# Will this change to a Trainium2 kernel pass its check?

The kernel runs 3 model parts in a row (fnetl, yuan, dsdec) on the 8 cores of one Trainium2 chip. It is written with Tile and Bass and kept as a source tree under src/, which a build step joins into one file. The check builds it, runs it in the instruction-level simulator with the race detector on, and compares the outputs with a reference. The source before the change passes.

## The change

~~~diff
--- a/src/fnetl/fold.py
+++ b/src/fnetl/fold.py
@@ -1,38 +1,31 @@
 import concourse.bass as bass
 from src.common import norms, tables
-from src.common.kinds import ALU, F32, P
+from src.common.kinds import ACT, ALU, F32, P
 from src.common.layout import cols
 from src.common.matmul import chain
-from src.fnetl.config import COLS, D, EPS, HALF, KT, NC, NT
+from src.fnetl.config import COLS, D, EPS, HALF, KT, NT
 def weights(ctx):
-    nc, w, upg, minus, consts = ctx.nc, ctx["f_up"], ctx["f_upg"], ctx["f_minus"], ctx.consts
+    nc, w, upg, consts = ctx.nc, ctx["f_up"], ctx["f_upg"], ctx.consts
     for k in range(KT):
         nc.vector.tensor_scalar(upg[:, k, :], w[:, k // 2, k % 2, :], consts.column("fnetl_g_a0", k), None, ALU.mult)
     nc.vector.tensor_copy(ctx["f_beta"][:].rearrange("p (c m) -> p c m", m=2), consts.tiles("fnetl_b_a0", KT))
-    sums = ctx.bank("colsum", [P, NC], F32)
-    chain(ctx, sums[:], [(consts.ones, upg[:, k, :]) for k in range(KT)])
-    nc.gpsimd.memset(minus[:], 0.0)
-    for row in (0, 32, 64):
-        nc.vector.tensor_scalar(minus[row : row + 1, :], sums[row : row + 1, :], -1.0, None, ALU.mult)
-    rest = minus[64:65, :]
-    nc.vector.scalar_tensor_tensor(rest, sums[64:65, :], -1.0, rest, ALU.mult, ALU.subtract)
-    bias = ctx.bank("bias", [P, NT], F32)
+    ps = ctx.bank("fold", [P, 2, NT], F32)
     for n in range(NT):
-        chain(ctx, bias[:, n : n + 1], [(cols(w[:, k // 2, k % 2, :], n), ctx["f_beta"][:, k : k + 1]) for k in range(KT)])
+        chain(ctx, ps[:, 0, n : n + 1], [(cols(w[:, k // 2, k % 2, :], n), ctx["f_beta"][:, k : k + 1]) for k in range(KT)])
+        chain(ctx, ps[:, 1, n : n + 1], [(cols(upg[:, k, :], n), consts.ones[:, :1]) for k in range(KT)])
     out = ctx["f_bias"][:].rearrange("p (c m) -> p c m", m=2)
-    nc.vector.tensor_tensor(out, bias[:].rearrange("p (c m) -> p c m", m=2), consts.tiles("fnetl_b_m0up", NT), ALU.add)
+    nc.vector.tensor_tensor(out, ps[:, 0].rearrange("p (c m) -> p c m", m=2), consts.tiles("fnetl_b_m0up", NT), ALU.add)
+    nc.vector.tensor_copy(ctx["f_colsum"][:], ps[:, 1])
 def stats(ctx):
-    nc, got, mean, rstd, tmp, mean3 = ctx.nc, ctx["f_sumsg"], ctx["f_mean"], ctx["f_rstd"], ctx["f_tmp"], ctx["f_mean3"]
+    nc, got, rstd, shift, tmp = ctx.nc, ctx["f_sumsg"], ctx["f_rstd"], ctx["f_shift"], ctx["f_tmp"]
     for par in (1, 0):
         first, second = (ctx.bank(n, [P, COLS], F32, "side") for n in ("s1", "s2"))
         for i, ps in enumerate((first, second)):
             nc.tensor.matmul(ps[:], lhsT=ctx["f_eight"][:], rhs=got[:, par, i, :], start=True, stop=True)
-        nc.vector.tensor_scalar(mean[:, par], first[:], 1.0 / D, None, ALU.mult)
-        nc.vector.tensor_tensor(tmp[:, par], mean[:, par], mean[:, par], ALU.mult)
+        nc.scalar.activation(tmp[:, par], first[:], ACT.Square, scale=1.0 / D)
         nc.vector.scalar_tensor_tensor(tmp[:, par], second[:], 1.0 / D, tmp[:, par], ALU.mult, ALU.subtract)
         norms.rsqrt(ctx, rstd[:, par], tmp[:, par], EPS)
-        nc.vector.tensor_copy(mean3[:, par, :], mean[:96, par])
-        nc.vector.tensor_tensor(mean3[32:64, par, :], mean[32:64, par], mean3[32:64, par, :], ALU.subtract)
+        nc.vector.scalar_tensor_tensor(shift[:, par], first[:], -1.0 / D, rstd[:, par], ALU.mult, ALU.mult)
     tables.use(ctx, tables.GELU)
 def residual(ctx):
     nc, consts = ctx.nc, ctx.consts
@@ -41,8 +34,8 @@
         own = bass.ds(ctx.me * HALF, HALF)
         def over(t):
             return t[:, par, own][:, None, :].to_broadcast([P, KT, HALF])
-        nc.vector.tensor_tensor(c[:], ctx[f"f_xg{par}"][:, :, own], over(ctx["f_mean"]), ALU.subtract)
-        nc.vector.tensor_tensor(c[:], c[:], over(ctx["f_rstd"]), ALU.mult)
+        nc.vector.tensor_tensor(c[:], ctx[f"f_xg{par}"][:, :, own], over(ctx["f_rstd"]), ALU.mult)
+        nc.vector.tensor_tensor(c[:], c[:], over(ctx["f_shift"]), ALU.add)
         nc.vector.tensor_tensor(four(c), four(c), consts.wide("fnetl_g_a0", KT, c), ALU.mult)
         nc.vector.tensor_tensor(four(c), four(c), consts.wide("fnetl_b_a0", KT, c), ALU.add)
         nc.vector.tensor_tensor(four(out), four(c), consts.wide("fnetl_b_m0down", KT, c), ALU.add)
--- a/src/fnetl/mix_time.py
+++ b/src/fnetl/mix_time.py
@@ -19,24 +19,28 @@
                 ctx.nc.tensor.transpose(ps[64 * i : 64 * i + 64, at : at + n], half, ident[:n, :n])
     evac.copy(ctx.nc, ctx[f"f_{name}T"][:, t, :], ps[:], "vector" if t % 2 else "scalar")
 def run(ctx):
-    nc, a, x = ctx.nc, ctx["f_a"], ctx["f_xT"]
-    for name in ("cos", "sin"):
+    a, cuts = ctx["f_a"], {par: slice(COLS * (1 - par), COLS * (1 - par) + COLS) for par in (1, 0)}
+    banks = {par: ctx.bank("y", [P, COLS], F32) for par in (1, 0)}
+    for i, name in enumerate(("cos", "sin")):
         for t in range(TT):
             turn(ctx, name, t)
+        for par in (1, 0):
+            pairs = [(a[:, t, i, :], ctx[f"f_{name}T"][:, t, cuts[par]]) for t in range(TT)]
+            chain(ctx, banks[par][:], pairs, start=i == 0, stop=i == 1)
+            if i:
+                finish(ctx, par, banks[par])
     for par in (1, 0):
-        ps, v = ctx.bank("y", [P, COLS], F32), ctx[f"f_v{par}"]
-        cut = slice(COLS * (1 - par), COLS * (1 - par) + COLS)
-        chain(ctx, ps[:], [(a[:, t, i, :], ctx[f"f_{n}T"][:, t, cut]) for i, n in enumerate(("cos", "sin")) for t in range(TT)])
-        own = x[:, bass.ds(ctx.me, 1)].rearrange("p o t n -> p (o t) n")
-        nc.vector.tensor_tensor(
-            v[:, :256].rearrange("p (t n) -> p t n", t=2), ps[:, :256].rearrange("p (t n) -> p t n", t=2), own[:, par:4:2, :], ALU.add
-        )
-        nc.vector.tensor_tensor(v[:, 256:], ps[:, 256:], own[:, 4, 64 * par : 64 * par + 64], ALU.add)
-        ctx.exchange.gather(f"f_xg{par}", v[:])
-        nc.vector.tensor_tensor(ctx[f"f_vq{par}"][:], v[:], v[:], ALU.mult)
-        for i, src in enumerate((v, ctx[f"f_vq{par}"])):
+        for i, src in enumerate((ctx[f"f_v{par}"], ctx[f"f_vq{par}"])):
             row = ctx.bank("sums", [1, COLS], F32)
-            nc.tensor.matmul(row[:], lhsT=ctx.consts.ones[:, :1], rhs=src[:], start=True, stop=True)
-            nc.scalar.copy(ctx["f_sums"][:, par, i, :], row[:])
+            ctx.nc.tensor.matmul(row[:], lhsT=ctx.consts.ones[:, :1], rhs=src[:], start=True, stop=True)
+            ctx.nc.scalar.copy(ctx["f_sums"][:, par, i, :], row[:])
     ctx.exchange.meet("f_sumsg", ctx["f_sums"][:])
+def finish(ctx, par, ps):
+    nc, v = ctx.nc, ctx[f"f_v{par}"]
+    own = ctx["f_xT"][:, bass.ds(ctx.me, 1)].rearrange("p o t n -> p (o t) n")
+    two = "p (t n) -> p t n"
+    nc.vector.tensor_tensor(v[:, :256].rearrange(two, t=2), ps[:, :256].rearrange(two, t=2), own[:, par:4:2, :], ALU.add)
+    nc.vector.tensor_tensor(v[:, 256:], ps[:, 256:], own[:, 4, 64 * par : 64 * par + 64], ALU.add)
+    ctx.exchange.gather(f"f_xg{par}", v[:])
+    nc.vector.tensor_tensor(ctx[f"f_vq{par}"][:], v[:], v[:], ALU.mult)
 
--- a/src/fnetl/mlp.py
+++ b/src/fnetl/mlp.py
@@ -8,7 +8,7 @@
     banks = []
     for n in range(NT):
         ps = ctx.bank("up", [P, COLS], F32)
-        chain(ctx, ps[:], [(cols(ctx["f_upg"][:, k, :], n), xg[:, k, :]) for k in range(KT)], stop=False)
+        chain(ctx, ps[:], [(cols(ctx["f_upg"][:, k, :], n), xg[:, k, :]) for k in range(KT)])
         banks.append(ps)
         if not stats:
             finish(ctx, par, n, ps, pre, hid)
@@ -18,9 +18,10 @@
             finish(ctx, par, n, ps, pre, hid)
 def finish(ctx, par, n, ps, pre, hid):
     nc = ctx.nc
-    nc.tensor.matmul(ps[:], lhsT=cols(ctx["f_minus"], n), rhs=ctx["f_mean3"][:, par, :], start=False, stop=True)
-    nc.vector.tensor_tensor(pre[:, n % 2, :], ps[:], ctx["f_rstd"][:, par], ALU.mult)
-    nc.scalar.activation(hid[:, n, :], pre[:, n % 2, :], ACT.Gelu_apprx_tanh, bias=ctx["f_bias"][:, n : n + 1])
+    out = pre[:, n % 2, :]
+    nc.vector.tensor_tensor(out, ps[:], ctx["f_rstd"][:, par], ALU.mult)
+    nc.vector.scalar_tensor_tensor(out, ctx["f_shift"][:, par], ctx["f_colsum"][:, n : n + 1], out, ALU.mult, ALU.add)
+    nc.scalar.activation(hid[:, n, :], out, ACT.Gelu_apprx_tanh, bias=ctx["f_bias"][:, n : n + 1])
 def down(ctx, par):
     nc, w, hid, part = ctx.nc, ctx["f_down"], ctx[f"f_hid{par}"], ctx[f"f_part{par}"]
     for m in range(KT):
--- a/src/fnetl/plan.py
+++ b/src/fnetl/plan.py
@@ -7,16 +7,15 @@
     for name in ("cos", "sin"):
         plan.tile(f"f_{name}T", [P, TT, T], "f_time", "f_time")
     plan.tile("f_upg", [P, KT, NC], "f_fold", "f_up0")
-    plan.tile("f_minus", [96, NC], "f_fold", "f_up0")
+    plan.tile("f_colsum", [P, NT], "f_fold", "f_up0", F32)
     plan.tile("f_bias", [P, NT], "f_fold", "f_up0", F32)
     plan.tile("f_beta", [P, KT], "f_fold", "f_fold")
     plan.tile("f_sums", [1, 2, 2, COLS], "f_time", "f_up1", F32)
     plan.tile("f_sumsg", [8, 2, 2, COLS], "start", "f_up1", F32)
     plan.tile("f_eight", [8, P], "start", "f_up1", F32)
-    plan.tile("f_mean", [P, 2, COLS], "f_up1", "f_up0", F32)
+    plan.tile("f_shift", [P, 2, COLS], "f_up1", "f_up0", F32)
     plan.tile("f_rstd", [P, 2, COLS], "f_up1", "f_up0", F32)
     plan.tile("f_tmp", [P, 2, COLS], "f_up1", "f_up1", F32)
-    plan.tile("f_mean3", [96, 2, COLS], "f_up1", "f_up0")
     plan.tile("f_y0g", [P, 8, KT, HALF], "late", "f_out0")
     plan.tile("f_y0c", [P, KT, 8 * HALF], "f_out0", "f_out0")
     plan.tile("f_rows1", [P, 3, 1024], "f_out1", "y_normed")
--- a/src/schedule.py
+++ b/src/schedule.py
@@ -44,7 +44,6 @@
     ("f_time", mix_time.run, CRITICAL),
     ("f_fold", fold.weights, FILLER),
     ("d_tables", d_prepare.tables, FILLER),
-    ("warm0", lambda ctx: warm(ctx, 12), FILLER),
     ("f_up1", lambda ctx: mlp.up(ctx, 1, fold.stats), CRITICAL),
     ("f_down1", lambda ctx: mlp.down(ctx, 1), CRITICAL),
     ("f_rest", fold.residual, FILLER),
@@ -54,7 +53,6 @@
     ("f_norm_b1", lambda ctx: norm_b.run(ctx, 1), CRITICAL),
     ("f_hand", hand_on, CRITICAL),
     ("f_down0", lambda ctx: mlp.down(ctx, 0), FILLER),
-    ("warm1", lambda ctx: warm(ctx, 12), FILLER),
     ("late", lambda ctx: ctx.exchange.open("late", LATE), CRITICAL),
     ("y_squares", qkv.squares, CRITICAL),
     ("y_fuse_v", lambda ctx: prepare.fuse(ctx, "y_wv", 1, 512), FILLER),
@@ -66,7 +64,6 @@
     ("y_project", project.run, CRITICAL),
     ("f_send0", f_output.send, FILLER),
     ("f_out1", f_output.odd, FILLER),
-    ("warm2", lambda ctx: warm(ctx, 8), FILLER),
     ("y_normed", ffn.normed, CRITICAL),
     ("y_glu", ffn.glu, CRITICAL),
     ("d_uk", d_prepare.turn_uk, FILLER),
@@ -84,16 +81,13 @@
     ("d_send", value.send, CRITICAL),
     ("y_reduce", ffn.reduce, FILLER),
     ("y_rows", y_output.rows, FILLER),
-    ("warm3", lambda ctx: warm(ctx, 6), FILLER),
     ("d_value", value.run, CRITICAL),
     ("d_project", value.project, CRITICAL),
     ("f_out0", f_output.even, FILLER),
-    ("warm4", lambda ctx: warm(ctx, 8), FILLER),
     ("d_x4", value.sum_parts, CRITICAL),
     ("y_out", y_output.send, FILLER),
     ("d_glu", d_ffn.glu, CRITICAL),
     ("d_down", d_ffn.down, CRITICAL),
-    ("warm5", lambda ctx: warm(ctx, 20), FILLER),
     ("d_out", d_ffn.out, CRITICAL),
 )
 def loads(ins):
~~~

## Review

The change reorders the time mix, drops the f_mean and f_mean3 tiles, adds f_shift and f_colsum, and removes the steps warm0 to warm5. Which files make up src, so that the bank, exchange and arena code can be located?

~~~text
$ wc -l src/*
    1 src/NAME
  206 src/build.py
   64 src/common/arena.py
   36 src/common/consts.py
   30 src/common/context.py
   11 src/common/evac.py
   37 src/common/exchange.py
   12 src/common/kinds.py
   22 src/common/layout.py
    6 src/common/matmul.py
   21 src/common/norms.py
    5 src/common/order.py
   11 src/common/softmax.py
   37 src/common/stream.py
    7 src/common/tables.py
   12 src/common/transposes.py
   71 src/dsdec/attend.py
   29 src/dsdec/config.py
   37 src/dsdec/ffn.py
   25 src/dsdec/loads.py
   28 src/dsdec/newtoken.py
   50 src/dsdec/plan.py
   44 src/dsdec/prepare.py
   43 src/dsdec/query.py
   33 src/dsdec/value.py
   18 src/fnetl/config.py
   50 src/fnetl/fold.py
   21 src/fnetl/loads.py
   31 src/fnetl/mix_depth.py
   41 src/fnetl/mix_time.py
   30 src/fnetl/mlp.py
   26 src/fnetl/norm_b.py
   17 src/fnetl/output.py
   38 src/fnetl/plan.py
   19 src/main.py
  114 src/schedule.py
   42 src/yuan/attend.py
   16 src/yuan/config.py
   58 src/yuan/ffn.py
   24 src/yuan/loads.py
    6 src/yuan/output.py
   37 src/yuan/plan.py
   29 src/yuan/prepare.py
   15 src/yuan/project.py
   45 src/yuan/qkv.py
 1555 total
~~~

The listing answered which files hold the common code. How does src/common/arena.py place tiles by stage, and do removed names matter?

~~~text
$ cat -n src/common/arena.py | sed -n '1,64p'
1	import math
2	from src.common.kinds import BANK, BF16, width
3	CONSTS = 2_560
4	TOP = 212_736
5	BANKS = {"main": (0, 1, 2, 3, 4, 5), "side": (6, 7)}
6	def size(shape, dtype):
7	    return -(-math.prod(shape[1:]) * width(dtype) // 32) * 32
8	class Plan:
9	    def __init__(self, stages):
10	        self.index = {name: i for i, name in enumerate(stages)}
11	        self.items, self.at = {}, {}
12	    def tile(self, name, shape, first, last, dtype=BF16):
13	        assert name not in self.items, name
14	        life = self.index[first], self.index[last]
15	        assert life[0] <= life[1], (name, first, last)
16	        self.items[name] = (tuple(shape), dtype, life)
17	    def pack(self):
18	        short = []
19	        for power in (1.0, 0.5, 0.25, 2.0, 0.0, 0.75, 1.5, 3.0):
20	            short.append(self._first_fit(power))
21	            if short[-1] <= 0:
22	                return
23	        raise AssertionError(f"the plan is {min(short)} bytes too large")
24	    def _first_fit(self, power):
25	        def key(item):
26	            shape, dtype, (a, b) = item[1]
27	            return -size(shape, dtype) * (b - a + 2) ** power
28	        placed, over = [], 0
29	        for name, (shape, dtype, (a, b)) in sorted(self.items.items(), key=key):
30	            n, at = size(shape, dtype), CONSTS
31	            rivals = sorted((lo, hi) for lo, hi, x, y in placed if x <= b and a <= y)
32	            for lo, hi in rivals:
33	                if at + n <= lo:
34	                    break
35	                at = max(at, hi)
36	            over = max(over, at + n - TOP)
37	            placed.append((at, at + n, a, b))
38	            self.at[name] = at
39	        return over
40	class Arena:
41	    def __init__(self, sbuf, psum):
42	        self.sbuf, self.psum = sbuf, psum
43	        self.turns = {"main": 0, "side": 0}
44	        self.count = 0
45	    def _name(self, name):
46	        self.count += 1
47	        return f"{name}_{self.count}"
48	    def place(self, name, shape, dtype, at):
49	        assert at % 32 == 0 and 0 <= at and at + size(shape, dtype) <= TOP, (name, at)
50	        return self.sbuf.tile(list(shape), dtype, name=self._name(name), offset=at)
51	    def bank(self, name, shape, dtype, ring):
52	        assert math.prod(shape[1:]) * width(dtype) <= BANK, (name, shape)
53	        turn, banks = self.turns[ring], BANKS[ring]
54	        self.turns[ring] = turn + 1
55	        at = banks[turn % len(banks)]
56	        return self.psum.tile(list(shape), dtype, name=self._name(name), offset=at * BANK)
57	class Span:
58	    def __init__(self, start, end=TOP):
59	        self.at, self.end = start, end
60	    def take(self, shape, dtype):
61	        at = self.at
62	        self.at += size(shape, dtype)
63	        assert self.at <= self.end, (at, shape, self.end)
64	        return at
~~~

The arena lines rank tiles by size times a power of stage span (lines 25 to 38), so removing stage names can move placements, and lines 51 to 56 rotate six main banks and two side banks. How many banks do the transposes in mix_time take between the allocation and the use of y?

~~~text
$ cat -n src/fnetl/mix_time.py | sed -n '1,41p'
1	import concourse.bass as bass
2	from src.common import evac
3	from src.common.kinds import ALU, BF16, F32, P
4	from src.common.layout import cols
5	from src.common.matmul import chain
6	from src.fnetl.config import COLS, T, TT
7	BLOCKS = [(c, m, 128 if c < 2 else 64) for m in (1, 0) for c in range(3)]
8	def turn(ctx, name, t):
9	    table, ident = ctx[f"f_{name}"], ctx.consts.ident
10	    ps = ctx.bank("tT", [P, T], BF16)
11	    for c, m, n in BLOCKS:
12	        at = COLS * (1 - m) + 128 * c
13	        rows = table[:n, c, m, :]
14	        if t < TT - 1:
15	            ctx.nc.tensor.transpose(ps[:, at : at + n], cols(rows, t), ident[:n, :n])
16	        else:
17	            for i in range(2):
18	                half = rows[:, 512 + i :: 2]
19	                ctx.nc.tensor.transpose(ps[64 * i : 64 * i + 64, at : at + n], half, ident[:n, :n])
20	    evac.copy(ctx.nc, ctx[f"f_{name}T"][:, t, :], ps[:], "vector" if t % 2 else "scalar")
21	def run(ctx):
22	    nc, a, x = ctx.nc, ctx["f_a"], ctx["f_xT"]
23	    for name in ("cos", "sin"):
24	        for t in range(TT):
25	            turn(ctx, name, t)
26	    for par in (1, 0):
27	        ps, v = ctx.bank("y", [P, COLS], F32), ctx[f"f_v{par}"]
28	        cut = slice(COLS * (1 - par), COLS * (1 - par) + COLS)
29	        chain(ctx, ps[:], [(a[:, t, i, :], ctx[f"f_{n}T"][:, t, cut]) for i, n in enumerate(("cos", "sin")) for t in range(TT)])
30	        own = x[:, bass.ds(ctx.me, 1)].rearrange("p o t n -> p (o t) n")
31	        nc.vector.tensor_tensor(
32	            v[:, :256].rearrange("p (t n) -> p t n", t=2), ps[:, :256].rearrange("p (t n) -> p t n", t=2), own[:, par:4:2, :], ALU.add
33	        )
34	        nc.vector.tensor_tensor(v[:, 256:], ps[:, 256:], own[:, 4, 64 * par : 64 * par + 64], ALU.add)
35	        ctx.exchange.gather(f"f_xg{par}", v[:])
36	        nc.vector.tensor_tensor(ctx[f"f_vq{par}"][:], v[:], v[:], ALU.mult)
37	        for i, src in enumerate((v, ctx[f"f_vq{par}"])):
38	            row = ctx.bank("sums", [1, COLS], F32)
39	            nc.tensor.matmul(row[:], lhsT=ctx.consts.ones[:, :1], rhs=src[:], start=True, stop=True)
40	            nc.scalar.copy(ctx["f_sums"][:, par, i, :], row[:])
41	    ctx.exchange.meet("f_sumsg", ctx["f_sums"][:])
~~~

The bank at line 10 of mix_time is the one taken in turn. How does ctx.bank in src/common/context.py pick the default ring for a name, and is a filler step given a different ring?

~~~text
$ cat -n src/common/context.py | sed -n '1,30p'
1	from dataclasses import dataclass, field
2	from typing import Any
3	@dataclass
4	class Ctx:
5	    tc: Any
6	    nc: Any
7	    ins: dict
8	    outs: list
9	    arena: Any
10	    plan: Any
11	    stream: Any = None
12	    exchange: Any = None
13	    consts: Any = None
14	    me: Any = None
15	    stage: str = ""
16	    table: str = ""
17	    filler: bool = False
18	    banks: list = ()
19	    new_rows: Any = None
20	    marks: dict = field(default_factory=dict)
21	    kept: dict = field(default_factory=dict)
22	    def bank(self, name, shape, dtype, ring=None):
23	        return self.arena.bank(name, shape, dtype, ring or ("side" if self.filler else "main"))
24	    def mark(self, inst):
25	        self.marks.setdefault(self.stage, inst.ins)
26	    def __getitem__(self, name):
27	        if name not in self.kept:
28	            shape, dtype, _ = self.plan.items[name]
29	            self.kept[name] = self.arena.place(name, shape, dtype, self.plan.at[name])
30	        return self.kept[name]
~~~

Ring main serves a critical step, per line 23, so y and tT share six banks, and the two y banks would now be held across the turns. What is TT in src/fnetl/config.py, which sets how many tT banks come between?

~~~text
$ cat -n src/fnetl/config.py | sed -n '1,18p'
1	T, D, N = 640, 1024, 4096
2	COLS = T // 2
3	HALF = 40
4	KT = D // 128
5	TT = T // 128
6	NC = N // 8
7	NT = NC // 128
8	EPS = 1e-6
9	EIGHT = ("core_a", "core_b", "hbm")
10	FOUR = ("core_a", "core_b")
11	VECTORS = ("fnetl_g_a0", "fnetl_b_a0", "fnetl_b_m0down", "fnetl_g_b0", "fnetl_b_b0", "fnetl_b_m0up")
12	SPLIT = {
13	    "fnetl_cos_d": (None, FOUR),
14	    "fnetl_sin_d": (None, FOUR),
15	    "fnetl_w_m0up": (None, EIGHT),
16	    "fnetl_b_m0up": (EIGHT,),
17	    "fnetl_w_m0down": (EIGHT, None),
18	}
~~~

TT is 640 // 128 = 5. How does src/main.py open the PSUM pool that the arena's bank tiles come from?

~~~text
$ cat -n src/main.py | sed -n '1,19p'
1	import concourse.bass as bass
2	from concourse import mybir
3	from src import schedule
4	from src.common.arena import Arena
5	from src.common.context import Ctx
6	from src.common.exchange import Exchange
7	from src.common.stream import Stream
8	HAND_SET = {mybir.EngineType.PE, mybir.EngineType.Activation, mybir.EngineType.DVE, mybir.EngineType.SP}
9	def input_shard_spec():
10	    return dict(schedule.SPLIT)
11	def tile_stack_fnetl_yuan_dsdec_kernel(tc, ins, outs):
12	    with (
13	        tc.tile_pool(name="arena", bufs=1) as sbuf,
14	        tc.tile_pool(name="banks", bufs=1, space=bass.MemoryType.PSUM) as psum,
15	        tc.manual_schedule(engines=HAND_SET),
16	    ):
17	        ctx = Ctx(tc, tc.nc, ins, outs, Arena(sbuf, psum), schedule.plan(ins))
18	        ctx.stream, ctx.exchange = Stream(ctx, schedule.loads(ins)), Exchange(ctx)
19	        schedule.run(ctx)
~~~

src/main.py opens manual_schedule with PE, Activation, DVE and SP. Does chain in src/common/matmul.py accept start and stop keywords, and how are they applied to the first and last matmul?

~~~text
$ cat -n src/common/matmul.py | sed -n '1,6p'
1	def chain(ctx, out, pairs, start=True, stop=True):
2	    pairs = list(pairs)
3	    for i, (lhsT, rhs) in enumerate(pairs):
4	        inst = ctx.nc.tensor.matmul(out, lhsT=lhsT, rhs=rhs, start=start and i == 0, stop=stop and i == len(pairs) - 1)
5	        if i == 0:
6	            ctx.mark(inst)
~~~

chain passes start and stop through. Hazards so far: a tT bank on a live y bank, moved tiles, stats banks. What do the pages in docs say of manual offsets and of a tile slot released or overlapped?

~~~text
$ grep -rnE 'offset=|overlap|manual_schedule|release' docs
(library or docs, not printed)
~~~

The grep pointed to docs/trainium-docs/programming-models/02-tile.md lines 48 to 61, which say that tiles with offsets may overlap and that the first write of one waits for the last use of each tile that was written before it in the same place. What is the rule when an older tile is used again after a newer tile overlapping it is written?

~~~text
$ cat -n docs/trainium-docs/programming-models/02-tile.md | sed -n '26,80p'
(library or docs, not printed)
~~~

Lines 48 and 62 of that page say a first write waits for the last use of older tiles already written in the same place, and name a deadlock report for a same-instruction cycle. Which lines of src name warm steps, f_mean, f_mean3 or f_minus, so that a dropped stage or tile would raise a lookup error before the scheduler runs?

~~~text
$ grep -rnE 'warm|f_mean|f_minus' src
src/schedule.py:4:from src.common.order import warm
src/schedule.py:41:    ("warm", lambda ctx: warm(ctx, 12), FILLER),
src/schedule.py:47:    ("warm0", lambda ctx: warm(ctx, 12), FILLER),
src/schedule.py:57:    ("warm1", lambda ctx: warm(ctx, 12), FILLER),
src/schedule.py:69:    ("warm2", lambda ctx: warm(ctx, 8), FILLER),
src/schedule.py:87:    ("warm3", lambda ctx: warm(ctx, 6), FILLER),
src/schedule.py:91:    ("warm4", lambda ctx: warm(ctx, 8), FILLER),
src/schedule.py:96:    ("warm5", lambda ctx: warm(ctx, 20), FILLER),
src/common/order.py:2:def warm(ctx, n):
src/common/order.py:3:    ps = ctx.bank("warm", [P, 512], F32, "side")
src/fnetl/mlp.py:21:    nc.tensor.matmul(ps[:], lhsT=cols(ctx["f_minus"], n), rhs=ctx["f_mean3"][:, par, :], start=False, stop=True)
src/fnetl/plan.py:10:    plan.tile("f_minus", [96, NC], "f_fold", "f_up0")
src/fnetl/plan.py:16:    plan.tile("f_mean", [P, 2, COLS], "f_up1", "f_up0", F32)
src/fnetl/plan.py:19:    plan.tile("f_mean3", [96, 2, COLS], "f_up1", "f_up0")
src/fnetl/fold.py:8:    nc, w, upg, minus, consts = ctx.nc, ctx["f_up"], ctx["f_upg"], ctx["f_minus"], ctx.consts
src/fnetl/fold.py:25:    nc, got, mean, rstd, tmp, mean3 = ctx.nc, ctx["f_sumsg"], ctx["f_mean"], ctx["f_rstd"], ctx["f_tmp"], ctx["f_mean3"]
src/fnetl/fold.py:44:        nc.vector.tensor_tensor(c[:], ctx[f"f_xg{par}"][:, :, own], over(ctx["f_mean"]), ALU.subtract)
~~~

No printed plan line names a warm stage. The name lookups are one way to a refusal; the slot rule is another. How does the page describe PE order in manual_schedule and the deadlock report, and do its lines limit that to pool slots or add exceptions for offset tiles?

~~~text
$ cat -n docs/trainium-docs/programming-models/02-tile.md | sed -n '182,225p'
(library or docs, not printed)
~~~

Line 206 of the page, for engines ordered in a manual_schedule region, states a build stop when a slot is freed only by a later instruction of the same engine, and gives no exception. Besides the slot rule, the statistics must be checked; the up chain now closes its group before the statistics. In src/fnetl/mlp.py, how many up banks stay open at once, and where is finish run relative to stats?

~~~text
$ cat -n src/fnetl/mlp.py | sed -n '1,30p'
1	from src.common import evac
2	from src.common.kinds import ACT, ALU, F32, P
3	from src.common.layout import cols
4	from src.common.matmul import chain
5	from src.fnetl.config import COLS, HALF, KT, NT
6	def up(ctx, par, stats=None):
7	    nc, xg, pre, hid = ctx.nc, ctx[f"f_xg{par}"], ctx[f"f_pre{par}"], ctx[f"f_hid{par}"]
8	    banks = []
9	    for n in range(NT):
10	        ps = ctx.bank("up", [P, COLS], F32)
11	        chain(ctx, ps[:], [(cols(ctx["f_upg"][:, k, :], n), xg[:, k, :]) for k in range(KT)], stop=False)
12	        banks.append(ps)
13	        if not stats:
14	            finish(ctx, par, n, ps, pre, hid)
15	    if stats:
16	        stats(ctx)
17	        for n, ps in enumerate(banks):
18	            finish(ctx, par, n, ps, pre, hid)
19	def finish(ctx, par, n, ps, pre, hid):
20	    nc = ctx.nc
21	    nc.tensor.matmul(ps[:], lhsT=cols(ctx["f_minus"], n), rhs=ctx["f_mean3"][:, par, :], start=False, stop=True)
22	    nc.vector.tensor_tensor(pre[:, n % 2, :], ps[:], ctx["f_rstd"][:, par], ALU.mult)
23	    nc.scalar.activation(hid[:, n, :], pre[:, n % 2, :], ACT.Gelu_apprx_tanh, bias=ctx["f_bias"][:, n : n + 1])
24	def down(ctx, par):
25	    nc, w, hid, part = ctx.nc, ctx["f_down"], ctx[f"f_hid{par}"], ctx[f"f_part{par}"]
26	    for m in range(KT):
27	        ps = ctx.bank("down", [P, 8, HALF], F32)
28	        chain(ctx, ps[:], [(cols(w[:, n // 2, n % 2, :], m), hid[:, n, :]) for n in range(NT)])
29	        evac.copy(nc, part[:, :, m, :], ps[:], "scalar" if m % 2 else "vector")
30	    ctx.exchange.scatter(f"f_recv{par}", part[:])
~~~

In mlp.py stats precedes finish. Does the y bank cycle give the changed kernel a deadlock at build, and where?

## Verdict

1. The change allocates both y banks before the turns and splits each chain into a cos part (start) and a sin part (stop).
2. Before, mix_time.py lines 23 to 29 ran every turn first, so y was allocated and finished with no tT bank between.
3. arena.py lines 51 to 56 rotate the main ring over 6 banks. From a turn count b, y for par 1 takes b and y for par 0 takes b+1. TT = 640 // 128 = 5, so cos tT takes b+2 to b+6, and sin t=0 takes b+7, which is b+1 modulo 6: the bank of y for par 0.
4. Cos t=4 at b+6 shares the bank of y for par 1 but is written and copied before that y is first written, so it orders itself.
5. The cos chain has written y for par 0 when sin t=0 transposes. By 02-tile.md line 48 that first write waits for the last use of y, which is the DVE add in finish, after the sin chain. The sin chain stands later on PE, and main.py lines 8 and 15 fix PE order. Line 206 speaks of a slot freed by a later instruction of the same engine; here DVE frees it, but only after that later PE work, so the same build deadlock is likely.
6. Other hazards: one fold bank, s1 and s2 take side; four up banks fit six; no printed plan line names warm stages. SBUF packing after the stage removal was not computed and stays open, with fewer bytes planned. Step 5 weighs most: deadlock, at build.

Forecast: deadlock.

## The check

~~~text
tile_stack_fnetl_yuan_dsdec.py: 43 modules, 1384 lines
E   concourse.bass_interp.DeadlockException: Deadlock detected!
E   Tile y_wqk_87_646 (needed by I-2893, InstRemoteWaitInc from src/common/stream.py:30) is waiting for a slot of tag 'offset=33280 bytes=16384 bufs=1 align_bytes=32' of pool 'arena' (bufs=1); live tiles on the bytes of that tag's free slots: f_sin_17_163.
E   Tile tT_45_375 (needed by I-376, InstMatmult from src/fnetl/mix_time.py:15) is waiting for a slot of tag 'offset=10240 bytes=2048 bufs=1 align_bytes=32' of pool 'banks' (bufs=1); all of that tag's slots are held by y_38_317.
E   If the tiles on a line above must be live at the same time, raise bufs= for their tag or give some of them another tag.
E   If tiles on the same bytes must be live at the same time, give one of them other bytes, for example with offset= or a larger ring window.
Core 0 deadlocked waiting for tile slot y_wqk_87_646 (space=SB, bytes=2097152, tag=Some("offset=33280 bytes=16384 bufs=1 align_bytes=32_arena_95")) in I-2893
Core 0 deadlocked waiting for tile slot tT_45_375 (space=PSUM, bytes=262144, tag=Some("offset=10240 bytes=2048 bufs=1 align_bytes=32_banks_98")) in I-376
(cores stuck: [0]; every core's waits and its program are in check.log)
1 failed
~~~

## Finding the cause

The check confirmed a deadlock at build: the transpose of mix_time.py line 15 waits for tT_45_375 at offset 10240, held by y_38_317. Which instructions in check.log name y_38_317, tT_45_375 or another y tile?

~~~text
$ grep -rnE 'y_3[0-9]_|tT_45|I-376' check.log
2:Core 0, ins I-377, InstMatmult from src/fnetl/mix_time.py:15 deadlocked waiting for instruction I-376, InstMatmult from src/fnetl/mix_time.py:15 to start in instruction I-377
3:Core 0, ins I-378, InstMatmult from src/fnetl/mix_time.py:15 deadlocked waiting for instruction I-376, InstMatmult from src/fnetl/mix_time.py:15 to start in instruction I-378
5:Core 0, ins I-379, InstMatmult from src/fnetl/mix_time.py:15 deadlocked waiting for instruction I-376, InstMatmult from src/fnetl/mix_time.py:15 to start in instruction I-379
9:Core 0, ins I-380, InstMatmult from src/fnetl/mix_time.py:15 deadlocked waiting for instruction I-376, InstMatmult from src/fnetl/mix_time.py:15 to start in instruction I-380
13:Core 0, ins I-381, InstMatmult from src/fnetl/mix_time.py:15 deadlocked waiting for instruction I-376, InstMatmult from src/fnetl/mix_time.py:15 to start in instruction I-381
20:Core 0, ins I-383, InstActivation from src/common/evac.py:4 deadlocked waiting for instruction I-376, InstMatmult from src/fnetl/mix_time.py:15 to complete in instruction I-383
216:Core 0, ins I-451, InstMatmult from src/fnetl/mix_time.py:35 deadlocked waiting for instruction I-376, InstMatmult from src/fnetl/mix_time.py:15 to start in instruction I-451
220:Core 0, ins I-452, InstTensorCopy from src/fnetl/mix_time.py:36 deadlocked waiting for instruction I-376, InstMatmult from src/fnetl/mix_time.py:15 to start in instruction I-452
11011:Core 0, ins I-2846, BassTilePoolBoundary (release boundary of pool banks) from src/main.py:14 deadlocked waiting for instruction I-376, InstMatmult from src/fnetl/mix_time.py:15 to complete in instruction I-2846
12841:Core 0, ins I-2847, BassTilePoolBoundary (release boundary of pool arena) from src/main.py:13 deadlocked waiting for instruction I-376, InstMatmult from src/fnetl/mix_time.py:15 to complete in instruction I-2847
14989:Core 0, ins I-3019, BassTileRelease from test_sim_stack_fnetl_yuan_dsdec.py::865 deadlocked waiting for instruction I-376, InstMatmult from src/fnetl/mix_time.py:15 to complete in instruction I-3019
15347:Core 0, ins I-3029, BassTileRelease from test_sim_stack_fnetl_yuan_dsdec.py::865 deadlocked waiting for instruction I-376, InstMatmult from src/fnetl/mix_time.py:15 to complete in instruction I-3029
15507:Core 0, ins I-3057, BassTileRelease from test_sim_stack_fnetl_yuan_dsdec.py::865 deadlocked waiting for instruction I-376, InstMatmult from src/fnetl/mix_time.py:15 to complete in instruction I-3057
19107:Core 0 deadlocked waiting for tile slot tT_45_375 (space=PSUM, bytes=262144, tag=Some("offset=10240 bytes=2048 bufs=1 align_bytes=32_banks_98")) in instruction I-376
19333:E   Tile tT_45_375 (needed by I-376, InstMatmult from src/fnetl/mix_time.py:15) is waiting for a slot of tag 'offset=10240 bytes=2048 bufs=1 align_bytes=32' of pool 'banks' (bufs=1); all of that tag's slots are held by y_38_317.
~~~

A cure may move y to the two side banks. Which lines of src name the side ring explicitly, so that a holder of side banks during f_time can be looked for?

~~~text
$ grep -rnE '"side"' src
src/common/arena.py:5:BANKS = {"main": (0, 1, 2, 3, 4, 5), "side": (6, 7)}
src/common/arena.py:43:        self.turns = {"main": 0, "side": 0}
src/common/order.py:3:    ps = ctx.bank("warm", [P, 512], F32, "side")
src/common/context.py:23:        return self.arena.bank(name, shape, dtype, ring or ("side" if self.filler else "main"))
src/fnetl/fold.py:22:        first, second = (ctx.bank(n, [P, COLS], F32, "side") for n in ("s1", "s2"))
src/dsdec/newtoken.py:5:    ps = ctx.bank("new", [OWN, LAT + ROT], BF16, "side")
src/dsdec/newtoken.py:23:    ps = ctx.bank("newT", [P, CT + 1, OWN + 1], BF16, "side")
src/yuan/ffn.py:19:    sums = ctx.bank("ss2", [P, T], F32, "side")
src/yuan/qkv.py:43:        ps = ctx.bank("v", [P, 256], F32, "side")
~~~

The log shows I-377 to I-381 waiting for I-376 to start, and I-376 waiting on the slot of y_38_317; the grep shows two side banks and the critical f_time step naming none of them. Does moving both y banks to that ring let the kernel build, run and match the reference?

The build stops at tT_45_375, needed by I-376, the transpose at src/fnetl/mix_time.py line 15, on the slot at offset 10240 held by y_38_317. The changed run takes both y banks from the main ring before the turns. With b the ring turn of the first y, the second y takes b+1, the five cos transposes take b+2 to b+6, and the first sin transpose takes b+7. The main ring has six banks (arena.py line 5), so b+7 is the bank of the second y. The cos chain has written that y, and its last reader in finish needs the sin chain, which follows I-376 on PE in manual order. Holding y on the main ring from the cos chain through the sin turns likely set it off. The y_wqk line, held by f_sin, likely follows from the same stop.

~~~diff
--- a/src/fnetl/mix_time.py
+++ b/src/fnetl/mix_time.py
@@ -20,7 +20,7 @@
     evac.copy(ctx.nc, ctx[f"f_{name}T"][:, t, :], ps[:], "vector" if t % 2 else "scalar")
 def run(ctx):
     a, cuts = ctx["f_a"], {par: slice(COLS * (1 - par), COLS * (1 - par) + COLS) for par in (1, 0)}
-    banks = {par: ctx.bank("y", [P, COLS], F32) for par in (1, 0)}
+    banks = {par: ctx.bank("y", [P, COLS], F32, "side") for par in (1, 0)}
     for i, name in enumerate(("cos", "sin")):
         for t in range(TT):
             turn(ctx, name, t)
~~~

The build likely succeeds, since the ten tT banks rotate in the main ring while the two y banks hold the two side banks until finish has read them. The run then likely passes the race detector and matches the reference, with the packing settled because this build already reached the scheduler.

~~~text
tile_stack_fnetl_yuan_dsdec.py: 43 modules, 1384 lines
Relative error of output 0 in the simulator: 4.028e-03
Relative error of output 1 in the simulator: 7.251e-03
Relative error of output 2 in the simulator: 8.254e-03
1 passed
~~~

## Why

In src/fnetl/mix_time.py the changed run takes both y banks from the six-bank main ring of src/common/arena.py before its transposes. With b the ring turn of the first y, the second takes b+1, the five cos tT b+2 to b+6, and the first sin tT b+7, the bank of the second y. That y already holds the cos part, and the adds in finish that read it need the sin chain, written after this transpose in the PE order that src/main.py fixes. The build stopped with tT_45_375 waiting for the slot held by y_38_317; with only the y banks moved to the side ring, it passed.

In these runs, a y begun before the sin turns and finished after them failed where a sin tT came round to its bank; a y begun after all turns, or kept on the side ring, held.

Read before the verdict: src/common/arena.py:1-64, src/fnetl/mix_time.py:1-41, src/common/context.py:1-30, src/fnetl/config.py:1-18, src/main.py:1-19, src/common/matmul.py:1-6, docs/trainium-docs/programming-models/02-tile.md:26-80, docs/trainium-docs/programming-models/02-tile.md:182-225, src/fnetl/mlp.py:1-30.
